# Will this change to a Trainium2 kernel pass its check?

The kernel runs 3 model parts in a row (commandr, nemotron, minicpmd) on the 8 cores of one Trainium2 chip. It is written with Tile and Bass and kept as a source tree under src/, which a build step joins into one file. The check builds it, runs it in the instruction-level simulator with the race detector on, and compares the outputs with a reference. The source before the change passes.

## The change

~~~diff
--- a/src/commandr/loads.py
+++ b/src/commandr/loads.py
@@ -23,10 +23,6 @@
     for m, col in enumerate("kv"):
         L.qkv.w |= {(col, 8 * c + k): load.tile[:, m, k, :] for k in range(8)}
     return [load]
-def rotary(L):
-    t = L.tables.cs
-    rows = [L.ins[k][:, :].rearrange("(i p) e -> p i e", p=P) for k in ("cos", "sin")]
-    return [Load(t, *((t[:, n], rows[n]) for n in (0, 1)))]
 def gate_up(L, g):
     sources = [[_chunk(L.ins[name], c, group_cols(g)) for name in ("w_gate", "w_up")] for c in range(4)]
     loads = [L.fetch(f"w_gu{g}_{c}", *both) for c, both in enumerate(sources)]
--- a/src/commandr/out.py
+++ b/src/commandr/out.py
@@ -1,5 +1,5 @@
 from src.common.base import P
-from src.common.pe import accumulate, copy
+from src.common.pe import accumulate
 from src.common.pipeline import fill_and_empty
 from src.commandr.config import HEADS, PAIRS, SPLIT
 class Output:
@@ -27,14 +27,13 @@
                 into(0, pairs=range(PAIRS - 1), last=False)
                 into(1, pairs=range(PAIRS - 1), last=False)
             return into(n, first=False, heads=(), pairs=(PAIRS - 1,))
-        def empty(n):
-            b = blocks[n]
-            return copy(L, "a", part[:, b.start - c0 : b.stop - c0], banks[n][:, 0 : b.stop - b.start])
-        ns = range(len(blocks))
+        moves = [
+            [("a", part[:, b.start - c0 : b.stop - c0], bank[:, 0 : b.stop - b.start])] for b, bank in zip(blocks, banks)
+        ]
         weights = [first if c1 <= SPLIT else rest for first, rest in self.rows.values()]
         read = [t[:] for t in (L.att.mix, *L.mlp.hid, *weights)]
         fill_and_empty(
-            L, f"out{i}_{c0}", [lambda n=n: fill(n) for n in ns], [[("a", lambda n=n: empty(n))] for n in ns],
+            L, f"out{i}_{c0}", [lambda n=n: fill(n) for n in range(len(blocks))], moves,
             read=read, shared=[part[:]], written=[[bank[:]] for bank in banks],
         )
 
--- a/src/commandr/qkv.py
+++ b/src/commandr/qkv.py
@@ -32,8 +32,8 @@
         swap = L.tables.swap[:].rearrange("p e two -> p (e two)")
         L.pe.matmul(swapped[:, 0:T], lhsT=swap, rhs=raw[:], start=True, stop=True)
         a, b = (L.temps[k].tile(f"rot_{k}_{col}", [P, T], F32) for k in "bc")
-        L.dve.tensor_tensor(a[:], exact, L.tables.table["cos"][:], op=ALU.mult)
-        L.dve.tensor_tensor(b[:], swapped[:, 0:T], L.tables.table["sin"][:], op=ALU.mult)
+        L.dve.tensor_tensor(a[:], exact, L.tables.turned[0][:], op=ALU.mult)
+        L.dve.tensor_tensor(b[:], swapped[:, 0:T], L.tables.turned[1][:], op=ALU.mult)
         head = HEADS if col == "k" else int(col[1])
         L.dve.tensor_tensor(L.att.qkT[:, head, :], a[:], b[:], op=ALU.add)
 
--- a/src/commandr/stages.py
+++ b/src/commandr/stages.py
@@ -25,7 +25,7 @@
     front += loads.w_q(L, 4, 8) + loads.w_kv(L, 0)
     for c in (1, 2, 3):
         front += loads.x_chunk(L, c) + loads.w_q(L, 8 * c, 8 * c + 8) + loads.w_kv(L, c)
-    L.stream.run("front", front + loads.rotary(L) + loads.gate_up(L, 0))
+    L.stream.run("front", front + L.tables.angles.loads() + loads.gate_up(L, 0))
 def project_inputs(L):
     norm, qkv = L.norm, L.qkv
     token_tiles = [slice(0, P), slice(P, 2 * P), slice(2 * P, T + 1)]
--- a/src/commandr/tables.py
+++ b/src/commandr/tables.py
@@ -1,8 +1,8 @@
 from src.common.base import BF16, P
 from src.common.consts import causal
-from src.common.order import unhold
+from src.common.pe import copy, to_columns
+from src.common.rotary import Angles
 from src.commandr.config import CHUNK, HD, MASK_NEG, NT, T
-from src.common.pe import copy, to_columns, transposed
 class Tables:
     def __init__(self, L):
         self.L = L
@@ -10,7 +10,9 @@
         causal(L.nc, self.causal[:], MASK_NEG)
         self.gain_rows = L.scratch.tile("gain_rows", [4, CHUNK])
         self.gain = L.tile("gain", [P, 4, 8], band="early")
-        self.cs = L.tile("cs", [P, 2, NT, HD // 2], band="early")
+        self.angles = Angles(L, "early", P, NT, HD // 2, neighbours=True)
+        self.swap = L.tile("swap", [P, HD // 2, 2], band="early")
+        self.turned = [L.tile(name, [P, T], band="early") for name in ("cosT", "sinT")]
     def transpose_gain(self):
         L = self.L
         out = L.bank("gain", shape=[P, 8, 4])
@@ -18,26 +20,12 @@
         to_columns(L.pe, out, [rows[:, k, :] for k in range(8)], L.const.ident[0:4, 0:4])
         copy(L, "a", self.gain[:].rearrange("p c k -> p k c"), out[:])
     def prepare_rotary(self):
-        L, act = self.L, self.L.act
-        self.swap = L.tile("swap", [P, HD // 2, 2], band="early")
+        L = self.L
         ident = L.const.ident[:].rearrange("p (e two) -> p e two", two=2)
-        self.twice = {k: L.tile(f"twice_{k}", [P, NT, HD // 2, 2], band="early") for k in ("cos", "sin")}
-        even = {}
-        for half, sign in ((0, -1.0), (1, 1.0)):
-            written = {
-                "swap": act.copy(self.swap[:, :, half], ident[:, :, 1 - half]),
-                "cos": act.copy(self.twice["cos"][:, :, :, half], self.cs[:, 0]),
-                "sin": act.mul(self.twice["sin"][:, :, :, half], self.cs[:, 1], sign),
-            }
-            for name, odd in written.items() if half else ():
-                unhold(L.tc, odd, [even[name]], "the even and the odd elements interleave but share no byte")
-            even = written
+        self.angles.double("a")
+        L.act.mul(self.swap[:, :, 0], ident[:, :, 1], -1.0)
+        L.act.copy(self.swap[:, :, 1], ident[:, :, 0])
     def transpose_rotary(self):
-        L = self.L
-        self.table = {}
-        for n, (name, twice) in enumerate(self.twice.items()):
-            table = self.table[name] = L.tile(f"{name}T", [P, T], band="early")
-            blocks = [twice[:, i].rearrange("t e two -> t (e two)") for i in range(NT)]
-            rows = table[:].rearrange("p (i t) -> p i t", i=NT)
-            transposed(L, "a", rows, L.bank("turn", n, [P, NT, P], BF16), blocks)
+        for c, table in enumerate(self.turned):
+            self.angles.by_head_dim("a", c, table[:], self.L.bank("turn", c, [P, NT, P], BF16))
 
--- a/src/common/consts.py
+++ b/src/common/consts.py
@@ -1,6 +1,6 @@
 from concourse import masks
 from src.common.arena import band, nbytes
-from src.common.base import ALU, BF16, F32, P
+from src.common.base import ALU, AX, BF16, F32, P
 class Consts:
     def __init__(self, arena, nc):
         where = band("shared")
@@ -21,4 +21,7 @@
         out=out, in_=out, pattern=[[-1, out.shape[-1]]], compare_op=ALU.not_equal, fill=fill, base=shift,
         channel_multiplier=1,
     )
+def group_sums(L, out, view):
+    with L.nc.allow_low_precision("sums of one-hot rows are exact"):
+        L.dve.tensor_reduce(out, view, AX, ALU.add)
 
--- a/src/common/pe.py
+++ b/src/common/pe.py
@@ -35,6 +35,8 @@
     return transposed(L, engine, dst, out, wide, L.const.ident_f32[0:n, 0:n])
 def to_columns(pe, out, rows, unit):
     side_by_side(pe, [out[:, n] for n in range(len(rows))], [(row, unit) for row in rows])
+def on_all_partitions(L, out, row, at=0):
+    L.mm(out, L.const.ones[at : at + 1, 0 : out.shape[0]], row, start=True)
 def warm(L, count, bank="warm", cols=512, rhs=None):
     acc = L.bank(bank) if isinstance(bank, str) else bank
     rhs = L.const.ones[:, 0:1].to_broadcast([P, cols]) if rhs is None else rhs
--- a/src/common/pipeline.py
+++ b/src/common/pipeline.py
@@ -1,17 +1,18 @@
 from src.common.order import section
+from src.common.pe import copy
 def fill_and_empty(L, name, fills, empties, read=(), shared=(), written=None, again=None):
-    letters = sorted({letter for one in empties for letter, _ in one})
+    letters = sorted({letter for copies in empties for letter, *_ in copies})
     emptied = []
     with section(L, name, ["t", *letters]) as s:
         for n, fill in enumerate(fills):
             filled = s.step("t", fill, emptied[n - again] if again and n >= again else ())
-            emptied.append([s.step(letter, empty, [filled]) for letter, empty in empties[n]])
-            for one in emptied[n]:
-                s.release(one, *(written[n] if written else ()))
+            emptied.append([s.step(one[0], lambda: copy(L, *one), [filled]) for one in empties[n]])
+            for step in emptied[n]:
+                s.release(step, *(written[n] if written else ()))
         s.release(filled, *read)
-        for one in s.last():
-            if one[0] != "t":
-                s.release(one, *shared)
+        for step in s.last():
+            if step[0] != "t":
+                s.release(step, *shared)
 def staggered(count, *stages):
     for n in range(count + max(lag for lag, _ in stages)):
         for lag, run in stages:
--- a/src/common/program.py
+++ b/src/common/program.py
@@ -3,6 +3,7 @@
 from src.common.consts import Consts
 from src.common.exchange import Exchange
 from src.common.order import Signals
+from src.common.pe import as_words
 from src.common.stream import Load, Stream
 class Program:
     def __init__(self, tc, ctx):
@@ -26,6 +27,11 @@
     def open(self, band, dtype=BF16, **shapes):
         for name, shape in shapes.items():
             setattr(self, name, self.tile(name, shape, dtype, band))
+    def zeros(self, band, dtype=BF16, **shapes):
+        self.open(band, dtype, **shapes)
+        for name, shape in shapes.items():
+            tile = getattr(self, name)[:]
+            self.pool.memset(as_words(tile) if dtype == BF16 and shape[-1] % 2 == 0 else tile, 0.0)
     def ring(self, band, size, count):
         return Ring(self.arena, self.plan.bands[band], size, count)
     def bank(self, name, n=0, shape=(P, 512), dtype=F32):
--- /dev/null
+++ b/src/common/rotary.py
@@ -0,0 +1,23 @@
+from src.common.pe import copy, transposed
+from src.common.stream import Load
+class Angles:
+    def __init__(self, L, band, rows, tiles, n, neighbours):
+        self.L, self.rows, self.tiles, self.n, self.neighbours = L, rows, tiles, n, neighbours
+        self.raw = L.tile("angles", [rows, 2, tiles, n], band=band)
+        self.twice = L.tile("angles_twice", [rows, 2, tiles, 2 * n], band=band)
+    def loads(self):
+        sources = [self.L.ins[k].rearrange("(i p) e -> p i e", p=self.rows) for k in ("cos", "sin")]
+        return [Load(self.raw, *((self.raw[:, c], source) for c, source in enumerate(sources)))]
+    def double(self, engine):
+        raw = self.raw[:].rearrange("p c i e -> p (c i) e")
+        if self.neighbours:
+            dst = self.twice[:].rearrange("p c i (e two) -> p (c i) e two", two=2)
+            copy(self.L, engine, dst, raw.unsqueeze(3).to_broadcast(list(dst.shape)))
+        else:
+            dst = self.twice[:].rearrange("p c i (two e) -> p (c i) two e", two=2)
+            copy(self.L, engine, dst, raw.unsqueeze(2).to_broadcast(list(dst.shape)))
+    def by_head_dim(self, engine, which, dst, out):
+        blocks = [self.twice[:, which, i] for i in range(self.tiles)]
+        rows = dst.rearrange("e (i t) -> e i t", i=self.tiles)
+        transposed(self.L, engine, rows, out, blocks, self.L.const.ident[0 : self.rows, 0 : self.rows])
+
--- a/src/minicpmd/keys.py
+++ b/src/minicpmd/keys.py
@@ -22,11 +22,11 @@
             rows = slice(64 * g, 64 * g + 64)
             last = L.pe.transpose(L.banks[b][:, 64 * n : 64 * n + 64], words[rows, :], L.const.ident_f32[rows, rows])
     return last
-def _evacuation(L, i, half, g, bank, engine):
+def _move(L, i, half, g, bank, engine):
     words = L.kt[i][:].rearrange("w t p k -> w t (p k)").bitcast(F32)
     dst = words.rearrange("w (n h j) p -> w h n j p", h=2, j=2)[:, half]
     src = L.banks[bank][:].rearrange("w (n j s) -> w n j s", j=2, s=64)
-    return copy(L, engine, dst[:, :, :, 64 * g : 64 * g + 64], src)
+    return engine, dst[:, :, :, 64 * g : 64 * g + 64], src
 def _open(L, i):
     if L.kt[i] is None:
         L.kt[i] = L.tile(f"kt{i}", [P, ST, P, 2])
@@ -34,14 +34,13 @@
     _open(L, i)
     _transposes(L, i, half, banks)
     for g, bank in enumerate(banks):
-        _evacuation(L, i, half, g, bank, engines[g])
+        copy(L, *_move(L, i, half, g, bank, engines[g]))
 def early_latents(L, i, pairs):
     _open(L, i)
     halves = list(enumerate(pairs))
     fill_and_empty(
         L, f"early_latents{i}", [lambda h=h, banks=banks: _transposes(L, i, h, banks) for h, banks in halves],
-        [[(e, lambda h=h, g=g, b=b, e=e: _evacuation(L, i, h, g, b, e)) for g, (e, b) in enumerate(zip("va", banks))]
-         for h, banks in halves],
+        [[_move(L, i, h, g, bank, "va"[g]) for g, bank in enumerate(banks)] for h, banks in halves],
         shared=[L.kt[i], L.lat[i], L.const.ident_f32, *(L.banks[b] for banks in pairs for b in banks)],
     )
 
--- a/src/minicpmd/tables.py
+++ b/src/minicpmd/tables.py
@@ -1,5 +1,6 @@
-from src.common.base import ALU, AX, BF16, F32, N_CORES, P
-from src.common.pe import accumulate, as_words, copy, in_turn, to_columns, transposes
+from src.common.base import ALU, BF16, F32, N_CORES, P
+from src.common.consts import group_sums
+from src.common.pe import as_words, copy, in_turn, on_all_partitions, to_columns, transposes
 from src.minicpmd.config import B, BL, C, D, H, HE, HL, HQ, KT, KV, ROT, ROW
 from src.minicpmd.loads import ROW_COS, ROW_END, ROW_GC, ROW_SIN
 from src.minicpmd.plan import SHAPES
@@ -17,10 +18,10 @@
     for row in (ROW_COS, ROW_SIN):
         copy(L, "v", L.rows[:, row + 16 : row + 32], L.rows[:, row : row + 16])
     L.rows_everywhere = L.bank("ahead", 1, [P, ROW_END])
-    accumulate(L.pe, L.rows_everywhere[:], [(ones[0:1, :], L.rows[:, 0:ROW_END])])
+    on_all_partitions(L, L.rows_everywhere[:], L.rows[:, 0:ROW_END])
     cols = L.bank("ahead", 0)
     for n, row in enumerate((ROW_COS, ROW_SIN)):
-        accumulate(L.pe, cols[64:96, n : n + 1], [(L.rows[:, row : row + 32], ones[0:1, 0:1])], first=n == 0)
+        L.mm(cols[64:96, n : n + 1], L.rows[:, row : row + 32], ones[0:1, 0:1], start=n == 0)
     cs, nsin, rope = _const(L, "cs", [P, 2], F32), _const(L, "nsin", [P, 1], F32), _const(L, "rope", [P, ROT])
     q = slice(64, 96)
     copy(L, "v", cs[q, :], cols[q, 0:2])
@@ -34,10 +35,9 @@
     mask = _const(L, "mask", [B, N_CORES], F32)
     sel4 = _const(L, "sel4", [B, BL])
     small = ident[0:B, 0:B].rearrange("p (r i) -> p r i", i=BL)
-    v.tensor_reduce(mask[:], small, AX, ALU.add)
-    with L.nc.allow_low_precision("sums of one-hot rows are exact"):
-        v.tensor_reduce(sel4[:], small.rearrange("p r i -> p i r"), AX, ALU.add)
-        v.tensor_reduce(_const(L, "s4", [P, B])[:], ident[:].rearrange("p (g b) -> p b g", g=4), AX, ALU.add)
+    group_sums(L, mask[:], small)
+    group_sums(L, sel4[:], small.rearrange("p r i -> p i r"))
+    group_sums(L, _const(L, "s4", [P, B])[:], ident[:].rearrange("p (g b) -> p b g", g=4))
     copy(L, "v", _const(L, "sel", [B, BL, 64])[:], sel4[:].unsqueeze(2).to_broadcast([B, BL, 64]))
     rows = L.rows_everywhere
     cos, sin = rows[0:B, ROW_COS : ROW_COS + ROT], rows[0:B, ROW_SIN : ROW_SIN + ROT]
--- a/src/nemotron/attention.py
+++ b/src/nemotron/attention.py
@@ -56,13 +56,12 @@
         return self.mix
 def open_heads(L):
     L.heads = [Head(L, h) for h in range(HEADS)]
-    L.v = L.tile("v", [128, 2, 128], band="attend")
-    L.pool.memset(L.v[:], 0.0)
+    L.zeros("attend", v=[128, 2, 128])
 def attention(L, send):
     h0, h1, h2 = L.heads
     gr, rep = {}, []
-    L.rows = L.tile("rows", [128, 3, T], band="attend")
-    L.rstd_bc = L.tile("rstd_bc", [128, T], F32, "attend")
+    L.open("attend", rows=[128, 3, T])
+    L.open("attend", F32, rstd_bc=[128, T])
     fix = lambda h: correct(L, L.z[h][:, 0:T], gr["q"], L.rows[:, h, :])
     busy = lambda: warm(L, 4, "warm_attention", cols=128)
     def tables():
--- a/src/nemotron/config.py
+++ b/src/nemotron/config.py
@@ -15,7 +15,6 @@
 C_COLS = 128
 XB = 2
 XC = KT // XB
-TQ = 24
 ON_ACT = (1, 4, 7, 9, 11)
 N_DVE = 4
 LATE = 4
--- a/src/nemotron/ffn.py
+++ b/src/nemotron/ffn.py
@@ -15,7 +15,7 @@
     for k in range(KT - LATE_UP):
         beside(between, k)
         sums.add([k], ALL)
-    gb = L.gb["up"][:, 0 : 2 * FF_T].rearrange("p (f i) -> p f i", i=2)
+    gb = L.gb_up[:, 0 : 2 * FF_T].rearrange("p (f i) -> p f i", i=2)
     for b in range(5):
         for f in range(b, FF_T, 5):
             sums.add(late, GAINS, [f])
@@ -43,8 +43,6 @@
         self.outs = [self.banks[c % count][:, c // count * 256 : c // count * 256 + T] for c in range(N_CORES)]
         weight = lambda c, k: weights[k][:, c * 128 : (c + 1) * 128]
         self.sums = Contraction(L, self.outs, weight, lambda k: L.hid[k], FF_T, clears=range(count))
-    def _move(self, c, cut=TOKENS):
-        return copy(self.L, in_turn("va", c), self.part[:, c, cut], self.outs[c][:, cut])
     def by_block(self):
         last = DOWN_CUTS[self.g][-2]
         self.sums.add(range(last), TOKENS)
@@ -52,7 +50,7 @@
             cut = slice(a * TH, (a + 1) * TH)
             for c in range(N_CORES):
                 self.sums.add(range(last, FF_T), cut, [c])
-                self._move(c, cut)
+                copy(self.L, in_turn("va", c), self.part[:, c, cut], self.outs[c][:, cut])
             yield cut
     def by_hand(self):
         def fill(c):
@@ -62,7 +60,7 @@
         tiles = range(N_CORES)
         fill_and_empty(
             self.L, f"down{self.g}", [lambda c=c: fill(c) for c in tiles],
-            [[(in_turn("va", c), lambda c=c: self._move(c))] for c in tiles],
+            [[(in_turn("va", c), self.part[:, c, :], self.outs[c])] for c in tiles],
             read=[*self.L.wd[self.g], *self.L.hid], shared=[self.part, *self.banks], again=4,
         )
 
--- a/src/nemotron/loads.py
+++ b/src/nemotron/loads.py
@@ -1,17 +1,15 @@
 from src.common.stream import Load
-from src.nemotron.config import DOWN_CUTS, HEADS, KT, ROT, T, TQ, XB, XC
+from src.nemotron.config import DOWN_CUTS, HEADS, KT, XB, XC
 def vectors(L):
     ins = L.ins
-    L.open("borrowed", b_row=[128, XC * 128], trig=[2 * TQ, T // TQ, ROT])
+    L.zeros("borrowed", b_row=[128, XC * 128])
     L.open("keep", g1=[128, KT], gb2_rows=[KT, 2, 128])
-    L.pool.memset(L.b_row[:], 0.0)
-    angles = [ins[k].rearrange("(q s) f -> q s f", q=TQ) for k in ("cos", "sin")]
     g1 = L.g1[:].rearrange("p (b c) -> p b c", b=XB)
     gb2 = [(L.gb2_rows[:, i, :], ins[k][:].rearrange("(k p) -> k p", p=128)) for i, k in enumerate(("g_m", "b_m"))]
     return [
         Load(L.g1, (g1, ins["g_a"][:].rearrange("(b p c) -> p b c", b=XB, p=128))),
         Load(L.b_row, (L.b_row[0:XB], ins["b_a"][:].rearrange("(b f) -> b f", b=XB))),
-        Load(L.trig, *((L.trig[i * TQ : (i + 1) * TQ], rows) for i, rows in enumerate(angles))),
+        *L.angles.loads(),
         Load(L.gb2_rows, *gb2),
     ]
 def k_q_v(L):
--- a/src/nemotron/norm1.py
+++ b/src/nemotron/norm1.py
@@ -1,14 +1,14 @@
 from src.common.base import ACTF, ALU, AX, F32
 from src.common.norm import Junk, roots_by_log, row_sums, times_gain, variance
-from src.common.pe import copy, scaled_copy, side_by_side, to_columns
+from src.common.pe import copy, on_all_partitions, scaled_copy, side_by_side, to_columns
 from src.nemotron.config import C_COLS, D, EPS, FF_T, KT, N_DVE, ON_ACT, T, TH, XB, XC
 def ones_under(L):
     for x in L.x:
         L.dve.memset(x[TH : TH + 1], 1.0)
 def center_rows(L):
-    c_sum, L.neg_c, L.pos_c = (L.tile(n, [TH, 2], F32, "keep") for n in ("c_sum", "neg_c", "pos_c"))
-    c16 = L.tile("c16", [TH, 2], band="keep")
-    v = L.dve
+    L.open("keep", F32, c_sum=[TH, 2], neg_c=[TH, 2], pos_c=[TH, 2])
+    L.open("keep", c16=[TH, 2])
+    v, c_sum, c16 = L.dve, L.c_sum, L.c16
     v.reduce_sum(out=c_sum[:], in_=L.x[0][0:TH, :, 0:C_COLS], axis=AX)
     v.tensor_scalar(out=c16[:], in0=c_sum[:], scalar1=1.0 / C_COLS, scalar2=None, op0=ALU.mult)
     v.tensor_scalar(out=L.neg_c[:], in0=c16[:], scalar1=-1.0, scalar2=None, op0=ALU.mult)
@@ -45,8 +45,7 @@
             times_gain(L, L.u[:, j0 : j0 + 2, 0:T], tiles, g1f[:, j0 : j0 + 2])
     bias_columns(L)
 def stats(L):
-    L.st = L.tile("st", [TH, 2, N_DVE, 6], F32, "keep")
-    L.ac = L.tile("ac", [TH, 2, 2], F32, "keep")
+    L.open("keep", F32, st=[TH, 2, N_DVE, 6], ac=[TH, 2, 2])
     n_act = D - N_DVE * 512
     junk = Junk(L.tile("junk", [TH, n_act], band="borrowed")[:])
     for i, func in ((0, ACTF.Identity), (1, ACTF.Square)):
@@ -90,8 +89,8 @@
     for k in ks:
         scaled_copy(L, L.rows[:, k], rep[:, 0:T], L.pick[:, k : k + 1])
 def spread_c(L):
-    L.c_bc = L.tile("c_bc", [128, T], F32, "borrowed")
-    out, row = L.bank("c"), L.idc[TH : TH + 1].rearrange("p a t -> p (a t)")
-    L.pe.matmul(out[:, 0:T], lhsT=L.const.ones[TH : TH + 1, :], rhs=row, start=True, stop=True)
+    L.open("borrowed", F32, c_bc=[128, T])
+    out = L.bank("c")
+    on_all_partitions(L, out[:, 0:T], L.idc[TH : TH + 1].rearrange("p a t -> p (a t)"), at=TH)
     copy(L, "a", L.c_bc[:], out[:, 0:T])
 
--- a/src/nemotron/oproj.py
+++ b/src/nemotron/oproj.py
@@ -4,8 +4,7 @@
 from src.common.routes import copy_by_rank
 from src.nemotron.config import HEADS, NO, T, TH
 def copy_own_columns(L):
-    L.x_own = L.tile("x_own", [128, 2, 384], band="borrowed")
-    L.pool.memset(L.x_own[:], 0.0)
+    L.zeros("borrowed", x_own=[128, 2, 384])
     columns = lambda rank: L.x[rank // 4][0:TH, :, 384 * (rank % 4) : 384 * (rank % 4 + 1)]
     copy_by_rank(L, lambda rank: [(L.x_own[0:TH], columns(rank))])
 def project_out(L):
--- a/src/nemotron/qkv.py
+++ b/src/nemotron/qkv.py
@@ -25,26 +25,26 @@
         yield h
 def gain_columns(L, tiles, name):
     for k, z in enumerate(tiles):
-        copy(L, "a", L.gb[name][:, 2 * k : 2 * k + 2], z[:, 192:194])
+        copy(L, "a", getattr(L, f"gb_{name}")[:, 2 * k : 2 * k + 2], z[:, 192:194])
 def gain_rows(L, name):
     rows = L.tile(f"gr_{name}", [128, 1, 128], band="keep")
-    transposed(L, "v", rows[:], L.bank(f"gain_{name}", shape=[128, 1, 128], dtype=BF16), [L.gb[name][:]])
+    transposed(L, "v", rows[:], L.bank(f"gain_{name}", shape=[128, 1, 128], dtype=BF16), [getattr(L, f"gb_{name}")[:]])
     return rows[:, 0]
 def correct(L, z, gr, row):
     return accumulate(L.pe, z, [(gr, row)], first=False)
 def rotate_keys(L):
-    L.kcs = L.tile("kcs", [128, 2, T], band="attend")
+    L.open("attend", kcs=[128, 2, T])
     k = L.kk[:, 0:T].unsqueeze(1).to_broadcast([128, 2, T])
     L.dve.tensor_tensor(out=L.kcs[:], in0=k, in1=L.rope_t[:], op=ALU.mult)
 def rotate_keys_2(L):
     ident, out = L.const.ident, L.bank("k_rot")
-    L.k_rot = L.tile("k_rot", [128, 2, T], band="attend")
+    L.open("attend", k_rot=[128, 2, T])
     for i, mats in enumerate(((ident, L.neg_rot), (L.rot, ident))):
         products = [(mats[m][:], L.kcs[:, m, :]) for m in range(2)]
         accumulate(L.pe, out[:, i * T : (i + 1) * T], products, first=i == 0)
     scaled_copy(L, L.k_rot[:].rearrange("p a t -> p (a t)"), out[:, 0 : 2 * T], SCORE_SCALE)
 def values(L):
-    L.vt = L.tile("vt", [128, T], band="attend")
+    L.open("attend", vt=[128, T])
     L.dve.tensor_tensor(out=L.vt[:], in0=L.zv[:, 0:T], in1=L.rstd_bc[:], op=ALU.mult)
 def values_2(L):
     out = L.bank("v_t", shape=[128, 2, 128], dtype=BF16)
--- a/src/nemotron/stages.py
+++ b/src/nemotron/stages.py
@@ -12,7 +12,7 @@
 from src.nemotron.oproj import copy_own_columns, project_out, send_x2
 from src.nemotron.plan import make_plan
 from src.nemotron.qkv import ALL, open_k
-from src.nemotron.tables import double_angles, make_selections, make_tables, rope_columns
+from src.nemotron.tables import double_angles, make_tables, open_angles, rope_columns
 def open_layer(program, ins, out):
     L = Layer(program, "nemotron", ins, out, make_plan())
     L.wu, L.wd = {}, {}
@@ -20,9 +20,9 @@
     return L
 def prepare(L):
     ones_under(L)
+    open_angles(L)
     L.stream.run("vectors", loads.vectors(L))
     make_tables(L)
-    make_selections(L)
 def first_norm(L):
     L.act.preload_act_table_set("natural_log_exp_and_others")
     center_rows(L)
--- a/src/nemotron/tables.py
+++ b/src/nemotron/tables.py
@@ -1,59 +1,43 @@
-from src.common.base import ALU, AX, BF16, F32, N_CORES
-from src.common.consts import causal, diagonal
-from src.nemotron.config import FF_T, MASKED, ROT, T, TH, TQ
+from src.common.base import ALU, BF16, F32, N_CORES
+from src.common.consts import causal, diagonal, group_sums
+from src.common.rotary import Angles
+from src.nemotron.config import FF_T, MASKED, ROT, T, TH
+SQUARE = [128, 128]
 def make_tables(L):
     pool, ident = L.pool, L.const.ident
-    L.idc = L.tile("idc", [TH + 1, 2, TH], band="keep")
+    L.open("keep", idc=[TH + 1, 2, TH], mask=[128, 2, TH])
     for a in range(2):
         pool.tensor_copy(L.idc[0:TH, a, :], ident[0:TH, 0:TH])
-    L.gb = {k: L.tile(f"gb_{k}", [128, 128], band="keep") for k in ("k", "q", "v", "up")}
-    L.cols = L.tile("cols", [128, 2, 128], band="keep")
-    L.diag = L.tile("diag", [128, 2, TH], band="keep")
-    for t in (*L.gb.values(), L.cols, L.diag):
-        pool.memset(t[:], 0.0)
-    L.mask = L.tile("mask", [128, 2, TH], band="keep")
     causal(L.nc, L.mask[:], MASKED)
-    L.rot, L.neg_rot = (L.tile(n, [128, 128], band="keep") for n in ("rot", "neg_rot"))
+    L.zeros("keep", gb_k=SQUARE, gb_q=SQUARE, gb_v=SQUARE, gb_up=SQUARE, cols=[128, 2, 128], diag=[128, 2, TH])
+    L.zeros("keep", rot=SQUARE, neg_rot=SQUARE)
     for t, hi, lo in ((L.rot, -1.0, 1.0), (L.neg_rot, 1.0, -1.0)):
-        pool.memset(t[:], 0.0)
         diagonal(L.nc, t[0:ROT, :], ROT, hi)
         diagonal(L.nc, t[ROT : 2 * ROT, :], 0, lo)
-    L.unit_cols = L.tile("unit_cols", [128, 2, 128], band="keep")
-    pool.memset(L.unit_cols[:], 0.0)
+    L.zeros("keep", unit_cols=[128, 2, 128])
     for i in range(2):
         pool.memset(L.unit_cols[:, i, i : i + 1], 1.0)
-def make_selections(L):
-    ident = L.const.ident
-    L.pick = L.tile("pick", [128, FF_T], F32, "keep")
-    L.dve.reduce_sum(out=L.pick[:], in_=ident[:, 0 : 2 * FF_T].rearrange("p (k q) -> p k q", q=2), axis=AX)
+    L.open("keep", F32, pick=[128, FF_T])
+    group_sums(L, L.pick[:], ident[:, 0 : 2 * FF_T].rearrange("p (k q) -> p k q", q=2))
     n = 2 * N_CORES
-    L.parity = L.tile("parity", [n, 2], F32, "keep")
-    L.odd_even = L.tile("odd_even", [n, 2], band="keep")
-    L.dve.reduce_sum(out=L.parity[:], in_=ident[0:n, 0:n].rearrange("p (k q) -> p q k", q=2), axis=AX)
-    L.pool.tensor_copy(L.odd_even[:], L.parity[:])
+    L.open("keep", odd_even=[n, 2])
+    group_sums(L, L.odd_even[:], ident[0:n, 0:n].rearrange("p (k q) -> p q k", q=2))
+def open_angles(L):
+    L.angles = Angles(L, "borrowed", TH, T // TH, ROT, neighbours=False)
 def double_angles(L):
-    L.trig2 = L.tile("trig2", [2 * TQ, T // TQ, 2, ROT], band="borrowed")
-    L.pool.tensor_copy(L.trig2[:], L.trig[:].unsqueeze(2).to_broadcast([2 * TQ, T // TQ, 2, ROT]))
-    L.rope_base = L.tile("rope_base", [128, 2, T], band="attend")
+    L.angles.double("p")
+    L.open("attend", rope_base=[128, 2, T])
     L.pool.memset(L.rope_base[64:128, 0, :], 1.0)
     L.pool.memset(L.rope_base[64:128, 1, :], 0.0)
 def rope_columns(L):
-    tabs = L.bank("angles")
-    out = tabs[0 : 2 * ROT, 0 : 2 * T].rearrange("p (i q s) -> p i q s", i=2, q=TQ)
-    for s in range(T // TQ):
-        L.pe.matmul(
-            out[:, :, :, s], lhsT=L.trig2[:, s].rearrange("p k f -> p (k f)"), rhs=L.const.ident[0 : 2 * TQ, 0 : 2 * TQ],
-            start=s == 0, stop=True, skip_group_check=True,
-        )
-    L.act.copy(out=L.rope_base[0 : 2 * ROT].rearrange("p a t -> p (a t)"), in_=tabs[0 : 2 * ROT, 0 : 2 * T])
+    out = L.bank("angles", shape=[2 * ROT, 2, T // TH, TH], dtype=BF16)
+    for c in range(2):
+        L.angles.by_head_dim("a", c, L.rope_base[0 : 2 * ROT, c, :], out[:, c])
 def norm1_tables(L):
     L.rstd_ps = L.bank("rstd")
     for a in range(2):
-        L.pe.matmul(
-            L.rstd_ps[:, a * TH : (a + 1) * TH], lhsT=L.const.ones[:], rhs=L.diag[:, a, :], start=a == 0, stop=True,
-            skip_group_check=True,
-        )
-    L.rope_t = L.tile("rope_t", [128, 2, T], band="attend")
+        L.mm(L.rstd_ps[:, a * TH : (a + 1) * TH], L.const.ones[:], L.diag[:, a, :], start=a == 0)
+    L.open("attend", rope_t=[128, 2, T])
     rstd = L.rstd_ps[:, 0:T].unsqueeze(1).to_broadcast([128, 2, T])
     L.dve.tensor_tensor(out=L.rope_t[:], in0=rstd, in1=L.rope_base[:], op=ALU.mult)
 
~~~

## Review

The diff replaces tiles cs and twice with Angles, drops the unhold in prepare_rotary and rewrites fill_and_empty. Which lines of src name the Tables methods, the bands, the pipeline helper, the turn bank and unhold?

~~~text
$ grep -rnE 'prepare_rotary|transpose_rotary|unhold|fill_and_empty|"early"|\btables\.|"turn"|early=|Tables\(|def (copy|transposed|accumulate|mm|step|release|section|tile|bank|as_words)\b' src
src/nemotron/norm1.py:36:        ps = L.bank("turn", pair)
src/nemotron/plan.py:8:    "c_row": 6, "turn": (0, 1, 2, 3, 4, 5, 6), "bias": 7, "angles": 3, "rstd": 3, "rep1": 0,
src/nemotron/ffn.py:3:from src.common.pipeline import beside, fill_and_empty, run_out, staggered
src/nemotron/ffn.py:63:        fill_and_empty(
src/nemotron/qkv.py:20:    yield "early"
src/commandr/stages.py:17:    L.scratch = L.ring("early", 2 * CHUNK, 4)
src/commandr/stages.py:19:    L.tables, L.norm = Tables(L), Norm(L)
src/commandr/stages.py:34:    L.tables.transpose_gain()
src/commandr/stages.py:85:                L.tables.prepare_rotary()
src/commandr/stages.py:96:            L.tables.transpose_rotary()
src/commandr/norm.py:28:        out = self.pt[i, c] = L.bank("turn", turn, [P, 8, P], BF16)
src/commandr/norm.py:33:        times_gain(self.L, out, self.pt.pop((i, c))[:], self.L.tables.gain[:, c, :])
src/commandr/norm.py:35:        copy(self.L, "a", self.hT[:, :, T], self.L.tables.gain[:].rearrange("p c k -> p (c k)"))
src/commandr/norm.py:49:            out, rows = L.bank("turn", n, [P, NT, P]), dst[:].rearrange("p (i t) -> p i t", i=NT)
src/commandr/tables.py:3:from src.common.order import unhold
src/commandr/tables.py:9:        self.causal = L.tile("causal", [P, P], band="early")
src/commandr/tables.py:12:        self.gain = L.tile("gain", [P, 4, 8], band="early")
src/commandr/tables.py:13:        self.cs = L.tile("cs", [P, 2, NT, HD // 2], band="early")
src/commandr/tables.py:20:    def prepare_rotary(self):
src/commandr/tables.py:22:        self.swap = L.tile("swap", [P, HD // 2, 2], band="early")
src/commandr/tables.py:24:        self.twice = {k: L.tile(f"twice_{k}", [P, NT, HD // 2, 2], band="early") for k in ("cos", "sin")}
src/commandr/tables.py:33:                unhold(L.tc, odd, [even[name]], "the even and the odd elements interleave but share no byte")
src/commandr/tables.py:35:    def transpose_rotary(self):
src/commandr/tables.py:39:            table = self.table[name] = L.tile(f"{name}T", [P, T], band="early")
src/commandr/tables.py:42:            transposed(L, "a", rows, L.bank("turn", n, [P, NT, P], BF16), blocks)
src/commandr/plan.py:14:    "warm": 1, "gain": 0, "turn": (6, 7), "qkv": (0, 1, 2, 3, 4, 5), "pT": 5, "mix": 4, "gate": (0, 2), "up": (1, 3),
src/commandr/plan.py:27:    bands = {"until_out": small.cut(9 * KIB), "small": small, "early": band("low", 0, EARLY)}
src/commandr/attention.py:9:        self.qkT = L.tile("qkT", [P, HEADS + 1, T], band="early")
src/commandr/attention.py:10:        self.v = L.tile("v", [P, NT, HD], band="early")
src/commandr/attention.py:12:        self.neg, self.row = L.ring("early", 4, 4), L.ring("early", 4, 4)
src/commandr/attention.py:13:        self.p, self.pT = L.ring("early", 2 * T, 4), L.ring("early", 2 * T, 3)
src/commandr/attention.py:17:        s = L.bank("turn", n)[:, 0:w]
src/commandr/attention.py:20:        L.dve.tensor_tensor(s[:, w - P :], s[:, w - P :], L.tables.causal[:], op=ALU.add)
src/commandr/loads.py:8:    rows = L.tables.gain_rows
src/commandr/loads.py:27:    t = L.tables.cs
src/commandr/qkv.py:7:        self.raw = L.ring("early", 2 * T, 3)
src/commandr/qkv.py:27:        transposed(L, "a", L.att.v[:], L.bank("turn", 0, [P, NT, P], BF16), blocks)
src/commandr/qkv.py:31:        swapped = L.bank("turn", turn)
src/commandr/qkv.py:32:        swap = L.tables.swap[:].rearrange("p e two -> p (e two)")
src/commandr/qkv.py:35:        L.dve.tensor_tensor(a[:], exact, L.tables.table["cos"][:], op=ALU.mult)
(64 lines in all)
~~~

The grep placed cs, swap, twice and the cosT and sinT tables in the early band of src/commandr/plan.py:27. The diff now opens angles, angles_twice, swap and both tables at construction. How large is the band, what may share it, and which banks are assigned?

~~~text
$ cat -n src/commandr/plan.py | sed -n '1,60p'
1	from src.common.arena import START, Plan, band
2	from src.commandr.config import CHUNK, HEADS, KT, NT, PAIRS, QC, SPLIT, T
3	KIB = 1024
4	HCOLS = T + 2
5	EARLY = 26848
6	HT = START["low"] + EARLY
7	RX = START["middle"]
8	RA = RX + 24 * KIB
9	RB = RA + 48 * KIB
10	RC = RB + 32 * KIB
11	ROW = 8 * KIB
12	assert HT + KT * HCOLS * 2 <= RX and RB + 2 * ROW == START["high"]
13	BANKS = {
14	    "warm": 1, "gain": 0, "turn": (6, 7), "qkv": (0, 1, 2, 3, 4, 5), "pT": 5, "mix": 4, "gate": (0, 2), "up": (1, 3),
15	    "out": (4, 5, 6, 7, 2, 3, 0, 1),
16	}
17	def make_plan():
18	    at = {"hT": HT}
19	    at |= {f"x{c}_{i}": RX + (c * NT + i) * CHUNK * 2 for c in range(4) for i in range(NT)}
20	    at |= {f"w_q{k}": RB + k * QC * 2 for k in range(0, KT, 4)}
21	    at |= {f"w_kv{c}": RC + c * 4 * KIB for c in range(4)}
22	    for g, (base, size) in enumerate(((RA, 12 * KIB), (RB, ROW), (RC, ROW))):
23	        at |= {f"w_gu{g}_{c}": base + c * size for c in range(4)}
24	    for n, row in enumerate([f"w_o{h}" for h in range(HEADS)] + [f"w_down{j}" for j in range(PAIRS)]):
25	        at |= {row: RX + n * ROW, row + "+": RX + n * ROW + 2 * SPLIT}
26	    small, low, high = band("small"), band("low"), band("high")
27	    bands = {"until_out": small.cut(9 * KIB), "small": small, "early": band("low", 0, EARLY)}
28	    bands |= {"part": low.cut(ROW), "between": low.cut(10 * KIB), "recv": low.cut(2 * ROW)}
29	    bands |= {"x_next": high.cut(12 * KIB), "out": high}
30	    return Plan(at, bands, BANKS)
~~~

The grep showed Tables constructed at src/commandr/stages.py:19, prepare_rotary run at line 85 and transpose_rotary at line 96. In what order do those lines stand against the other early tiles and the q, k and v work?

~~~text
$ cat -n src/commandr/stages.py | sed -n '1,80p'
1	from src.common.base import P
2	from src.common.pe import warm
3	from src.common.program import Layer
4	from src.commandr import loads
5	from src.commandr.attention import Attention
6	from src.commandr.config import (
7	    ATTENTION_AT, CHUNK, EVERYTHING, FINISH_QKV, HEADS, NT, PAIR_GROUPS, PAIRS, PAIRS_WITH_ATTENTION, QKV_COLS, T,
8	)
9	from src.commandr.mlp import MLP
10	from src.commandr.norm import Norm
11	from src.commandr.out import Output
12	from src.commandr.plan import make_plan
13	from src.commandr.qkv import QKV
14	from src.commandr.tables import Tables
15	def open_layer(program, ins, out):
16	    L = Layer(program, "commandr", ins, out, make_plan())
17	    L.scratch = L.ring("early", 2 * CHUNK, 4)
18	    L.temps = {x: L.ring("until_out", 4 * T, 1) for x in "abc"}
19	    L.tables, L.norm = Tables(L), Norm(L)
20	    L.qkv, L.mlp, L.output, L.att = QKV(L), MLP(L), Output(L), Attention(L)
21	    return L
22	def load_front(L):
23	    L.stream.run("gain", loads.gain(L), queue=L.nc.scalar)
24	    front = loads.x_chunk(L, 0, [0]) + loads.x_chunk(L, 0, [1]) + loads.w_q(L, 0, 4) + loads.x_chunk(L, 0, [2])
25	    front += loads.w_q(L, 4, 8) + loads.w_kv(L, 0)
26	    for c in (1, 2, 3):
27	        front += loads.x_chunk(L, c) + loads.w_q(L, 8 * c, 8 * c + 8) + loads.w_kv(L, c)
28	    L.stream.run("front", front + loads.rotary(L) + loads.gate_up(L, 0))
29	def project_inputs(L):
30	    norm, qkv = L.norm, L.qkv
31	    token_tiles = [slice(0, P), slice(P, 2 * P), slice(2 * P, T + 1)]
32	    warm(L, 10)
33	    norm.pivot_on_scalar(1)
34	    L.tables.transpose_gain()
35	    norm.gain_column()
36	    norm.pivot_on_vector(0)
37	    norm.centre(0, 0)
38	    norm.transpose(0, 0, 0)
39	    warm(L, 3)
40	    norm.pivot_on_scalar(2)
41	    norm.centre(1, 0)
42	    norm.transpose(1, 0, 1)
43	    norm.scale_by_gain(0, 0)
44	    norm.scale_by_gain(1, 0)
45	    norm.centre(2, 0)
46	    warm(L, 1)
47	    qkv.project(QKV_COLS[2:], token_tiles[0], range(0, 4))
48	    norm.transpose(2, 0, 0)
49	    norm.scale_by_gain(2, 0)
50	    for i in range(NT):
51	        norm.moments(i, 0)
52	    qkv.project(QKV_COLS[2:], token_tiles[1], range(0, 4))
53	    qkv.project(QKV_COLS[2:], token_tiles[2], range(0, 4))
54	    for i in range(NT):
55	        norm.centre(i, 1)
56	    qkv.project(QKV_COLS[2:], EVERYTHING, range(4, 8))
57	    qkv.project(QKV_COLS[:1], token_tiles[0], range(0, 1))
58	    qkv.project(QKV_COLS[:1], slice(P, T + 1), range(0, 1))
59	    qkv.project(QKV_COLS[:1], EVERYTHING, range(1, 8))
60	    norm.transpose(0, 1, 1)
61	    norm.scale_by_gain(0, 1)
62	    qkv.project(QKV_COLS[1:2], slice(0, 2 * P), range(0, 8))
63	    norm.transpose(1, 1, 0)
64	    norm.scale_by_gain(1, 1)
65	    qkv.project(QKV_COLS[1:2], token_tiles[2], range(0, 8))
66	    norm.transpose(2, 1, 1)
67	    norm.scale_by_gain(2, 1)
68	    for c in (1, 2, 3):
69	        kts = range(8 * c, 8 * c + 8)
70	        for i in range(NT):
71	            norm.moments(i, c)
72	            if c < 3:
73	                norm.centre(i, c + 1)
74	        order = QKV_COLS if c == 3 else QKV_COLS[2:] + QKV_COLS[:2]
75	        if c == 1:
76	            qkv.project(order[:2], slice(0, 2 * P), kts)
77	        for n, col in enumerate(order):
78	            qkv.project([col], token_tiles[2] if c == 1 and n < 2 else EVERYTHING, kts)
79	            if c < 3 and n in (1, 2, 4):
80	                i = (1, 2, 4).index(n)
~~~

Stages lines 17 to 28 open the tables before Attention, with the rotary load last but gate_up in stream front; plan.py:27-28 lets part and between begin again at the low band that early also covers. How do lines 80 to 140 order prepare_rotary, transpose_rotary, rotation and output?

~~~text
$ cat -n src/commandr/stages.py | sed -n '80,140p'
80	                i = (1, 2, 4).index(n)
81	                norm.transpose(i, c + 1, i + c)
82	                norm.scale_by_gain(i, c + 1)
83	            if c == 3 and n == 0:
84	                norm.finish()
85	                L.tables.prepare_rotary()
86	            if c == 3 and n == 3:
87	                norm.broadcast()
88	                qkv.evacuate("k")
89	            if c == 3 and n == 4:
90	                qkv.evacuate("v")
91	def _finish_qkv(L, q):
92	    for step, col in FINISH_QKV.get(q, ()):
93	        if step == "evacuate":
94	            L.qkv.evacuate(col)
95	        elif step == "rotary":
96	            L.tables.transpose_rotary()
97	        elif col == "v":
98	            L.qkv.transpose_v()
99	        else:
100	            L.qkv.rotate(col, q // 2)
101	def load_middle(L):
102	    heads = sum((loads.w_o(L, h) for h in range(HEADS - 1)), [])
103	    L.stream.run("middle", heads + loads.gate_up(L, 1) + loads.gate_up(L, 2))
104	    loads.residual(L)
105	def hidden_and_attention(L):
106	    assert len(ATTENTION_AT) == HEADS * NT + 4, "one slot per attention step"
107	    attention = L.att.steps()
108	    for j in range(PAIRS):
109	        if j < PAIRS_WITH_ATTENTION:
110	            sums = L.mlp.open_pair(j)
111	            for q in range(16):
112	                sums.add(range(2 * q, 2 * q + 2), EVERYTHING)
113	                if j == 0:
114	                    _finish_qkv(L, q)
115	                if (j, q) in ATTENTION_AT:
116	                    next(attention, None)
117	            L.mlp.activation(j, sums)
118	        else:
119	            L.mlp.pair(j)
120	        if j == PAIR_GROUPS[0][-1]:
121	            L.stream.run("output0", loads.w_o(L, HEADS - 1) + loads.w_down(L, 0) + loads.w_down(L, 1))
122	        if j == PAIR_GROUPS[1][-1]:
123	            L.stream.run("output1", loads.w_down(L, 2))
~~~

Lines 83-97 and 113-114 showed prepare_rotary after norm.finish and transpose_rotary during pair 0, before output work. The import of unhold and section in the diff points to src/common/order.py. How do unhold, section, step and release order the two swap writes and the fill_and_empty lambdas?

~~~text
$ cat -n src/common/order.py | sed -n '1,80p'
1	from contextlib import contextmanager
2	from concourse import mybir
3	ENGINES = {"t": "tensor", "v": "vector", "a": "scalar", "p": "gpsimd"}
4	SYNC = mybir.DependencyInfo(mybir.DependencyClass.Sync, mybir.DependencyReason.DATA)
5	def hold(tc, inst, after, reason):
6	    tc.add_manual_dep(inst, after.ins.name, SYNC, reason=reason)
7	def unhold(tc, inst, others, reason):
8	    for other in others:
9	        tc.declare_no_dep(inst.ins, other.ins, reason=reason)
10	    return inst
11	class Signals:
12	    def __init__(self, tc, sets=2, size=3):
13	        self.turn = 0
14	        self.sets = [[tc.alloc_semaphore(f"signal{s}{n}") for n in range(size)] for s in range(sets)]
15	    def take(self, count):
16	        self.turn += 1
17	        return self.sets[self.turn % len(self.sets)][:count]
18	class Section:
19	    def __init__(self, L, letters):
20	        self.nc, self.done = L.nc, {}
21	        self.sem = dict(zip(letters, L.signals.take(len(letters))))
22	        self.count = dict.fromkeys(letters, 0)
23	    def step(self, letter, run, after=()):
24	        for other, value in after:
25	            getattr(self.nc, ENGINES[letter]).wait_ge(self.sem[other], value)
26	        return self.mark(letter, run())
27	    def mark(self, letter, inst):
28	        inst.then_inc(self.sem[letter], 1)
29	        self.count[letter] += 1
30	        return letter, self.count[letter]
31	    def release(self, step, *tiles):
32	        letter, value = step
33	        self.done.setdefault((self.sem[letter], value), []).extend(tiles)
34	    def last(self):
35	        return list(self.count.items())
36	@contextmanager
37	def section(L, name, letters):
38	    one = Section(L, letters)
39	    with L.tc.tile_critical(name=name, done=one.done):
40	        yield one
41	        for step in one.last():
42	            one.release(step)
~~~

order.py:23-30 showed that step runs its callable at once and needs a returned instruction, so a late-bound lambda still sees its own loop variable; unhold only calls declare_no_dep for each pair. The diff calls copy, transposed and as_words in src/common/pe.py. What do they return, and which start flags do the transposes set?

~~~text
$ cat -n src/common/pe.py | sed -n '1,64p'
1	from src.common.base import ACTF, F32, P
2	def accumulate(pe, out, products, first=True, last=True):
3	    for n, (lhsT, rhs) in enumerate(products):
4	        matmul = pe.matmul(
5	            out, lhsT=lhsT, rhs=rhs, start=first and n == 0, stop=last and n == len(products) - 1,
6	            skip_group_check=True,
7	        )
8	    return matmul
9	class Contraction:
10	    def __init__(self, L, outs, lhs, rhs, count, clears=None):
11	        self.pe, self.outs, self.lhs, self.rhs, self.count = L.pe, outs, lhs, rhs, count
12	        self.clears = range(len(outs)) if clears is None else clears
13	    def add(self, tiles, cols, outs=None):
14	        last = {}
15	        for k in tiles:
16	            for o in range(len(self.outs)) if outs is None else outs:
17	                last[o] = self.pe.matmul(
18	                    self.outs[o][:, cols], lhsT=self.lhs(o, k), rhs=self.rhs(k)[:, cols],
19	                    start=k == 0 and not cols.start and o in self.clears, stop=k == self.count - 1,
20	                    skip_group_check=True,
21	                )
22	        return last
23	def side_by_side(pe, outs, products):
24	    for n, (out, (lhsT, rhs)) in enumerate(zip(outs, products)):
25	        pe.matmul(out, lhsT=lhsT, rhs=rhs, start=n == 0, stop=True, skip_group_check=True)
26	def transposes(pe, out, blocks, ident):
27	    for n, block in enumerate(blocks):
28	        pe.transpose(out[:, n], block, ident)
29	def transposed(L, engine, dst, out, blocks, ident=None):
30	    transposes(L.pe, out, blocks, L.const.ident[:] if ident is None else ident)
31	    return copy(L, engine, dst, out)
32	def spread(L, engine, dst, out, columns):
33	    n = columns[0].shape[0]
34	    wide = [column.to_broadcast([n, out.shape[0]]) for column in columns]
35	    return transposed(L, engine, dst, out, wide, L.const.ident_f32[0:n, 0:n])
36	def to_columns(pe, out, rows, unit):
37	    side_by_side(pe, [out[:, n] for n in range(len(rows))], [(row, unit) for row in rows])
38	def warm(L, count, bank="warm", cols=512, rhs=None):
39	    acc = L.bank(bank) if isinstance(bank, str) else bank
40	    rhs = L.const.ones[:, 0:1].to_broadcast([P, cols]) if rhs is None else rhs
41	    return [
42	        L.nc.tensor.matmul(acc[:, 0:cols], lhsT=L.const.ones[:], rhs=rhs, start=True, stop=True, skip_group_check=True)
43	        for _ in range(count)
44	    ]
45	def as_words(ap):
46	    return ap.bitcast(F32)
47	def copy(L, engine, dst, src):
48	    if engine == "a":
49	        return L.nc.scalar.copy(dst, src)
50	    return (L.nc.vector if engine == "v" else L.nc.gpsimd).tensor_copy(dst, src)
51	def scaled_copy(L, dst, src, scale):
52	    return L.nc.scalar.activation(dst, src, ACTF.Copy, scale=scale)
53	def in_turn(engines, n):
54	    return engines[n % len(engines)]
~~~

src/common/pe.py:26-31 and 47-50 showed transposes calling pe.transpose with an ident argument and no start flag, transposed returning its copy, and copy returning its instruction for letters a, v and any other; as_words at line 46 returns a bitcast view. The plan imports START, Plan and band from src/common/arena.py. Which lines there decide placement, sharing and dtype of a tile or ring?

~~~text
$ grep -rnE '^.+$' src/common/arena.py
1:from src.common.base import BF16, F32, P
2:SIZES = {"shared": 1024, "small": 20992, "low": 51552, "middle": 90112, "high": 49152}
3:START = {name: sum(list(SIZES.values())[:n]) for n, name in enumerate(SIZES)}
4:TOP = sum(SIZES.values())
5:GRAIN = 32
6:BANK = 2048
7:def nbytes(shape, dtype=BF16):
8:    size = 2 if dtype == BF16 else 4
9:    for n in shape[1:]:
10:        size *= n
11:    return -(-size // GRAIN) * GRAIN
12:class Band:
13:    def __init__(self, start, size):
14:        self.start, self.end, self.free = start, start + size, start
15:    def take(self, size):
16:        at = self.free
17:        self.free += -(-size // GRAIN) * GRAIN
18:        assert self.free <= self.end, f"bytes {self.start} .. {self.end} are full: {self.free}"
19:        return at
20:    def cut(self, size):
21:        return Band(self.take(size), size)
22:    def over(self):
23:        return Band(self.start, self.end - self.start)
24:def band(name, skip=0, size=None):
25:    return Band(START[name] + skip, SIZES[name] - skip if size is None else size)
26:class Ring:
27:    def __init__(self, arena, where, size, count):
28:        self.pool, self.count, self.at = arena.sbuf, count, where.take(count * nbytes([P, size // 2]))
29:    def tile(self, name, shape, dtype=BF16):
30:        return self.pool.tile(shape, dtype, name=name, tag=f"ring{self.at}", bufs=self.count, offset=self.at)
31:class Arena:
32:    def __init__(self, sbuf, psum):
33:        self.sbuf, self.psum = sbuf, psum
34:    def tile(self, name, shape, at, dtype=BF16):
35:        assert at + nbytes(shape, dtype) <= TOP, name
36:        return self.sbuf.tile(shape, dtype, name=name, offset=at)
37:    def bank(self, k, name, shape=(P, 512), dtype=F32):
38:        return self.psum.tile(list(shape), dtype, name=name, offset=BANK * k)
39:class Plan:
40:    def __init__(self, at, bands, banks):
(41 lines in all)
~~~

arena.py:34-36 places a tile at a fixed offset in one pool, and arena.py does not define mm. stages.py:15-21 opens the tables in open_layer, whose caller was not shown. Does src/schedule.py call open_layer while another layer still uses those bytes?

~~~text
$ cat -n src/schedule.py | sed -n '1,64p'
1	from src.commandr import stages as commandr
2	from src.commandr.collect import Collect
3	from src.minicpmd import loads as minicpmd_loads
4	from src.minicpmd import stages as minicpmd
5	from src.minicpmd.config import B
6	from src.minicpmd.ffn import store as store_minicpmd
7	from src.nemotron import loads as nemotron_loads
8	from src.nemotron import stages as nemotron
9	from src.nemotron.config import UP_FIRST
10	from src.nemotron.finish import open_outputs
11	from src.nemotron.finish import store as store_nemotron
12	def run(program, ins, outs):
13	    exchange, stream = program.exchange, program.stream
14	    c = commandr.open_layer(program, ins, outs[0])
15	    n = nemotron.open_layer(program, ins, outs[1])
16	    m = minicpmd.open_layer(program, ins, outs[2])
17	    commandr.load_front(c)
18	    commandr.project_inputs(c)
19	    commandr.load_middle(c)
20	    commandr.hidden_and_attention(c)
21	    collect = Collect(c, n.x)
22	    nemotron.prepare(n)
23	    last = [step for step in collect.steps if step.i == 2]
24	    with exchange.block("output", collect.sems, collect.outs):
25	        for before, step in zip([None, *collect.steps], collect.steps):
26	            collect.compute(step)
27	            if before and before not in last:
28	                collect.finish(before)
29	        collect.store_next()
30	        stream.run("projections", nemotron_loads.k_q_v(n))
31	        stream.run("first", nemotron_loads.out_proj(n) + nemotron_loads.up_proj(n, UP_FIRST))
32	        nemotron.first_norm(n)
33	        for step in last:
34	            collect.finish(step)
35	        collect.to_root()
36	    collect.store_rest()
37	    nemotron.attend(n)
38	    nemotron.project_and_share(n)
39	    nemotron.hidden(n)
40	    stream.run("front", minicpmd_loads.front(m))
41	    m.x = m.tile("x", [B, 3072])
42	    received = (*open_outputs(n), m.x, *minicpmd.received(m))
43	    with exchange.block("sums", nemotron.SUM_SEMS + minicpmd.SEMS, received):
44	        def beside_last_exchange():
45	            stream.run("cache", minicpmd_loads.cache(m), exchange.sends_into(n.recv[2]))
46	            minicpmd.prepare(m)
47	        nemotron.down_and_sum(n, beside_last_exchange, m.x, B)
48	        minicpmd.open_banks(m)
49	        store_nemotron(n)
50	        stream.run("gate_up", minicpmd_loads.gate_up(m))
51	        minicpmd.queries(m)
52	        minicpmd.keys(m)
53	        minicpmd.attention(m)
54	        minicpmd.output_projection(m)
55	        minicpmd.feed_forward(m)
56	    store_minicpmd(m)
~~~

schedule.py:14 opens the commandr tables first, so no earlier layer is beneath them, but nemotron.prepare at line 22 opens borrowed tiles before collect.compute. The diff moves raw and twice ahead of b_row there. Where does src/nemotron/plan.py place borrowed, keep and attend, and over which fixed tiles?

~~~text
$ cat -n src/nemotron/plan.py | sed -n '1,60p'
1	from src.common.arena import START, Plan, band
2	from src.nemotron.config import DOWN_CUTS, FF_T, HEADS, UP_FIRST, UP_SECOND, UP_THIRD
3	ROW = 8192
4	UP_AT = ROW - 4608
5	DOWN = 18432
6	KEEP = 7296
7	BANKS = {
8	    "c_row": 6, "turn": (0, 1, 2, 3, 4, 5, 6), "bias": 7, "angles": 3, "rstd": 3, "rep1": 0,
9	    "k": 7, "q": (5, 6, 4), "v": 2, "gain_k": 1, "gain_q": 7, "gain_v": 3, "k_rot": 2, "v_t": 3,
10	    "scores": (1, 0, 7), "mixed": (5, 6, 3), "warm_attention": 2, "c": 4, "gains2": 3, "x2": (3, 4, 6), "sums": 5,
11	    "warm_out": 7,
12	    "up": (0, 1, 2, 5, 6), "totals": 7, "rep2": 4, "gain_up": 3, "warm_up": 6,
13	    "down0": (3, 4, 7, 0), "down1": (2, 5, 6, 1), "down2": (3, 4, 7, 0, 2, 5, 6, 1),
14	    "residual": (2, 5), "reduce": (6, 1, 2, 5, 3, 4), "warm_down": 7,
15	}
16	def make_plan():
17	    low, middle, high, small = (START[k] for k in ("low", "middle", "high", "small"))
18	    qkv = ["wk0", "wk1", *(f"wq{k}" for k in range(6)), "wv0", "wv1"]
19	    at = {name: middle + ROW * n for n, name in enumerate(qkv)}
20	    at |= {f"x2_all{n}": middle + ROW * n for n in range(3)}
21	    at |= {"rows2": middle + 3 * ROW} | {f"relu{n}": middle + 4 * ROW + 768 * n for n in range(3)}
22	    row = 0
23	    for n, lo, hi in UP_FIRST + UP_SECOND + UP_THIRD:
24	        at[f"wu{n}_{lo}"] = middle + ROW * row + UP_AT
25	        row += hi - lo == 2
26	    at |= {"wu0_4": middle + 10 * ROW, "wu0_5": low + 2 * DOWN + 9984}
27	    for g, start in enumerate((high + 12288, high + 12288 + DOWN, low)):
28	        at |= {f"wd{g}{lo}": start + 2048 * lo for lo in DOWN_CUTS[g][:-1]}
29	    at |= {f"wo{h}": low + DOWN + 6144 * h for h in range(HEADS)}
30	    for n in range(3):
31	        at |= {f"part{n}": low + DOWN + 3072 * n, f"recv{n}": low + DOWN + 3072 * (3 + n)}
32	        at[f"mix_all{n}"] = high + 3072 * n
33	    at |= {"every": high, "u": low + 2 * DOWN, "h2": low + 2 * DOWN, "x0": high, "x1": high + 6144}
34	    keep = band("small", 0, KEEP)
35	    attend = band("small", KEEP)
36	    late = attend.over()
37	    borrowed = band("low", 8192, DOWN - 8192)
38	    at |= {f"hid{f}": late.take(384) for f in range(FF_T)}
39	    return Plan(at, {"keep": keep, "attend": attend, "late": late, "borrowed": borrowed}, BANKS)
~~~

nemotron/plan.py:37 puts borrowed at bytes 8192 to 18432 of low, the range that plan.py:28 of commandr cuts as between, after part of 8192; keep is small from 0. Whether anything lies there at prepare is still open. The diff adds zeros and calls mm and open: what do src/common/program.py's definitions take and do?

~~~text
$ cat -n src/common/program.py | sed -n '1,60p'
1	from src.common.arena import Arena, Ring, nbytes
2	from src.common.base import BF16, F32, P
3	from src.common.consts import Consts
4	from src.common.exchange import Exchange
5	from src.common.order import Signals
6	from src.common.stream import Load, Stream
7	class Program:
8	    def __init__(self, tc, ctx):
9	        self.tc, self.nc = tc, tc.nc
10	        sbuf = ctx.enter_context(tc.sbuf_pool(name="sbuf", bufs=1))
11	        psum = ctx.enter_context(tc.psum_pool(name="psum", bufs=1))
12	        ctx.enter_context(tc.manual_schedule())
13	        self.arena = Arena(sbuf, psum)
14	        self.stream, self.signals, self.exchange = Stream(tc), Signals(tc), Exchange(tc)
15	        self.const = Consts(self.arena, tc.nc)
16	class Layer:
17	    def __init__(self, program, name, ins, out, plan):
18	        self.tc, self.nc, self.arena = program.tc, program.nc, program.arena
19	        self.stream, self.signals, self.exchange = program.stream, program.signals, program.exchange
20	        self.const, self.plan, self.out = program.const, plan, out
21	        self.ins = {k.removeprefix(name + "_"): v for k, v in ins.items() if k.startswith(name + "_")}
22	        self.pe, self.act, self.dve, self.pool = self.nc.tensor, self.nc.scalar, self.nc.vector, self.nc.gpsimd
23	    def tile(self, name, shape, dtype=BF16, band=None):
24	        at = self.plan.at[name] if band is None else self.plan.bands[band].take(nbytes(shape, dtype))
25	        return self.arena.tile(name, shape, at, dtype)
26	    def open(self, band, dtype=BF16, **shapes):
27	        for name, shape in shapes.items():
28	            setattr(self, name, self.tile(name, shape, dtype, band))
29	    def ring(self, band, size, count):
30	        return Ring(self.arena, self.plan.bands[band], size, count)
31	    def bank(self, name, n=0, shape=(P, 512), dtype=F32):
32	        banks = self.plan.banks[name]
33	        return self.arena.bank(banks[n % len(banks)] if isinstance(banks, tuple) else banks, f"{name}{n}", shape, dtype)
34	    def fetch(self, name, *sources, band=None, row=None):
35	        shape = list(sources[0].shape)
36	        if len(sources) == 1:
37	            tile = self.tile(name, shape, band=band)
38	            return Load(tile, (tile[:], sources[0]), row=row)
39	        tile = self.tile(name, [shape[0], len(sources), *shape[1:]], band=band)
40	        return Load(tile, *((tile[:, n], source) for n, source in enumerate(sources)), row=row)
41	    def mm(self, out, lhsT, rhs, start=False):
42	        return self.pe.matmul(out, lhsT=lhsT, rhs=rhs, start=start, stop=True, skip_group_check=True)
~~~

program.py:23-42 showed tile taking band bytes in call order and mm as one matmul with stop set; zeros is not defined elsewhere there. Still open is who lies in between, part and until_out when nemotron.prepare opens borrowed and keep. Which src lines use those bands, and which still use a removed name such as trig, gb, table or parity?

~~~text
$ grep -rnE '"between"|"part"|"recv"|until_out|"borrowed"|L\.gb\b|L\.trig|\bTQ\b|parity|tables\.(table|cs|twice)|make_selections|double_angles\(|rope_columns\(|[( ]copy\(L, "a", part|band="small"' src
src/nemotron/stages.py:15:from src.nemotron.tables import double_angles, make_selections, make_tables, rope_columns
src/nemotron/stages.py:25:    make_selections(L)
src/nemotron/stages.py:30:    double_angles(L)
src/nemotron/stages.py:34:    rope_columns(L)
src/nemotron/stages.py:48:    L.part = L.tile("part", [2 * N_CORES, 2, T], band="keep")
src/nemotron/norm1.py:51:    junk = Junk(L.tile("junk", [TH, n_act], band="borrowed")[:])
src/nemotron/norm1.py:93:    L.c_bc = L.tile("c_bc", [128, T], F32, "borrowed")
src/nemotron/config.py:18:TQ = 24
src/nemotron/tables.py:3:from src.nemotron.config import FF_T, MASKED, ROT, T, TH, TQ
src/nemotron/tables.py:9:    L.gb = {k: L.tile(f"gb_{k}", [128, 128], band="keep") for k in ("k", "q", "v", "up")}
src/nemotron/tables.py:12:    for t in (*L.gb.values(), L.cols, L.diag):
src/nemotron/tables.py:25:def make_selections(L):
src/nemotron/tables.py:30:    L.parity = L.tile("parity", [n, 2], F32, "keep")
src/nemotron/tables.py:32:    L.dve.reduce_sum(out=L.parity[:], in_=ident[0:n, 0:n].rearrange("p (k q) -> p q k", q=2), axis=AX)
src/nemotron/tables.py:33:    L.pool.tensor_copy(L.odd_even[:], L.parity[:])
src/nemotron/tables.py:34:def double_angles(L):
src/nemotron/tables.py:35:    L.trig2 = L.tile("trig2", [2 * TQ, T // TQ, 2, ROT], band="borrowed")
src/nemotron/tables.py:36:    L.pool.tensor_copy(L.trig2[:], L.trig[:].unsqueeze(2).to_broadcast([2 * TQ, T // TQ, 2, ROT]))
src/nemotron/tables.py:40:def rope_columns(L):
src/nemotron/tables.py:42:    out = tabs[0 : 2 * ROT, 0 : 2 * T].rearrange("p (i q s) -> p i q s", i=2, q=TQ)
src/nemotron/tables.py:43:    for s in range(T // TQ):
src/nemotron/tables.py:45:            out[:, :, :, s], lhsT=L.trig2[:, s].rearrange("p k f -> p (k f)"), rhs=L.const.ident[0 : 2 * TQ, 0 : 2 * TQ],
src/nemotron/plan.py:39:    return Plan(at, {"keep": keep, "attend": attend, "late": late, "borrowed": borrowed}, BANKS)
src/nemotron/attention.py:19:        self.mix = L.tile(f"mix{h}", [128, T], band="borrowed")
src/nemotron/ffn.py:18:    gb = L.gb["up"][:, 0 : 2 * FF_T].rearrange("p (f i) -> p f i", i=2)
src/nemotron/loads.py:2:from src.nemotron.config import DOWN_CUTS, HEADS, KT, ROT, T, TQ, XB, XC
src/nemotron/loads.py:5:    L.open("borrowed", b_row=[128, XC * 128], trig=[2 * TQ, T // TQ, ROT])
src/nemotron/loads.py:8:    angles = [ins[k].rearrange("(q s) f -> q s f", q=TQ) for k in ("cos", "sin")]
src/nemotron/loads.py:14:        Load(L.trig, *((L.trig[i * TQ : (i + 1) * TQ], rows) for i, rows in enumerate(angles))),
src/nemotron/qkv.py:28:        copy(L, "a", L.gb[name][:, 2 * k : 2 * k + 2], z[:, 192:194])
src/nemotron/qkv.py:31:    transposed(L, "v", rows[:], L.bank(f"gain_{name}", shape=[128, 1, 128], dtype=BF16), [L.gb[name][:]])
src/nemotron/oproj.py:7:    L.x_own = L.tile("x_own", [128, 2, 384], band="borrowed")
src/commandr/stages.py:18:    L.temps = {x: L.ring("until_out", 4 * T, 1) for x in "abc"}
src/commandr/norm.py:10:        self.minus_d, self.rstd, self.rstd_q = (L.tile(n, [P, T], F32, "until_out") for n in ("minus_d", "rstd", "rstd_q"))
src/commandr/mlp.py:8:        self.hid = [L.tile(f"hid{j}", [P, T], band="small") for j in range(PAIRS)]
src/commandr/plan.py:27:    bands = {"until_out": small.cut(9 * KIB), "small": small, "early": band("low", 0, EARLY)}
src/commandr/plan.py:28:    bands |= {"part": low.cut(ROW), "between": low.cut(10 * KIB), "recv": low.cut(2 * ROW)}
src/commandr/collect.py:17:        part = L.plan.bands["part"]
src/commandr/collect.py:24:            self.recv[s] = L.tile(f"recv{name}", [P, N_CORES, s.n], band="out" if s.i == 2 else "recv")
src/commandr/attention.py:11:        self.mix = L.tile("mix", [P, HEADS, T], band="small")
(48 lines in all)
~~~

Those 40 of 48 lines show mix and hid in small after until_out, and each L.gb and trig line shown is edited by the diff; no shown commandr line opens between. Open: by_head_dim writes the second half of nemotron's angles bank while the scalar copy may read the first. Does lib treat a transpose as touching a whole PSUM bank?

~~~text
$ grep -rnE 'zero_region|pending_zero|is_transpose|zero region|same (PSUM )?bank|bank_(conflict|collision)' lib/concourse
(library or docs, not printed)
~~~

The lib lines list is_transpose fields in stubs and do not show whether a transpose touches a whole PSUM bank, so that hazard stays open. Also unread are imports left in files such as src/commandr/out.py, and the library's overlap rule. Does the check on the changed kernel agree with the likely pass?

## Verdict

1. Both layers now use Angles. Command-R's minus sign moves from the sine table to swap; column 2e gives minus raw element 2e+1, as the old product did, so the values agree.
2. Steps: order.py:23-30 calls run inside step, before the loop variable changes; pe.py:47-50 returns the instruction. The lambda is late-bound but is called while its variable still holds its own copy, and each step still increments its letter once.
3. Dropping unhold removes a declared non-dependency (order.py:7-10). The swap writes stay in order on the scalar engine, so this can add a wait but likely no cycle.
4. Bytes: schedule.py:14 opens the commandr tables first. The old and new table tiles have equal sums, so early likely still fits its 26848 bytes. Nemotron's borrowed (plan.py:37) starts at low+8192, over early; prepare opens it at schedule.py:22, after hidden_and_attention at line 20. Keep ends at 7296, inside until_out's 9 KiB; mix and hid lie in small after it. That the pool waits for overlapped readers is likely, not read.
5. Rotary order is unchanged: prepare_rotary at stages.py:85, transpose_rotary at line 96.
6. The risk that weighs most: rope_columns now transposes twice into bank 3 with a scalar copy between. The halves share no byte, but whether a transpose touches the whole bank was not shown. It stays open, as do unread imports; both are weighed as unlikely to fire.

Forecast: passes.

## The check

~~~text
tile_stack_commandr_nemotron_minicpmd.py: 50 modules, 2583 lines
Relative error of output 0 in the simulator: 4.200e-03
Relative error of output 1 in the simulator: 7.811e-03
Relative error of output 2 in the simulator: 8.590e-03
1 passed
~~~

## What the pass rests on

The changed kernel passed, with output errors from 4.200e-03 to 8.590e-03, so the answer holds, though the run does not show why. The diff rewrote fill_and_empty so each copy is given as a tuple and made in a lambda that step runs. Which wait orders each copy after its fill, and which lines hold it in src/common/pipeline.py?

~~~text
$ cat -n src/common/pipeline.py | sed -n '1,40p'
1	from src.common.order import section
2	from src.common.pe import copy
3	def fill_and_empty(L, name, fills, empties, read=(), shared=(), written=None, again=None):
4	    letters = sorted({letter for copies in empties for letter, *_ in copies})
5	    emptied = []
6	    with section(L, name, ["t", *letters]) as s:
7	        for n, fill in enumerate(fills):
8	            filled = s.step("t", fill, emptied[n - again] if again and n >= again else ())
9	            emptied.append([s.step(one[0], lambda: copy(L, *one), [filled]) for one in empties[n]])
10	            for step in emptied[n]:
11	                s.release(step, *(written[n] if written else ()))
12	        s.release(filled, *read)
13	        for step in s.last():
14	            if step[0] != "t":
15	                s.release(step, *shared)
16	def staggered(count, *stages):
17	    for n in range(count + max(lag for lag, _ in stages)):
18	        for lag, run in stages:
19	            if 0 <= n - lag < count:
20	                run(n - lag)
21	        yield
22	def run_out(steps):
23	    for _ in steps:
24	        pass
25	def beside(table, place):
26	    for at, run in table:
27	        if at == place:
28	            run()
~~~

pipeline.py:9 passes [filled] to step as the one listed wait of each copy on its fill. order.py:39 opens the section through tile_critical. Does lib/concourse/tile.py define tile_critical so that it orders accesses inside the section itself, and what does it say of entry and of done?

~~~text
$ grep -rnE 'def tile_critical|critical|uninitialized|potentially conflicting' lib/concourse/tile.py
(library or docs, not printed)
~~~

The lines of lib/concourse/tile.py mention critical sections and show no def tile_critical, so entry and done stay unanswered. The definition may be in a stub or another file of that library. Where is tile_critical defined?

~~~text
$ grep -rnE tile_critical lib/concourse
(library or docs, not printed)
~~~

The stub file lib/concourse/tile_rust.pyi declares tile_critical at line 849, with related notes at 673, 823 and 829. What does the declaration at line 849 say of the accesses inside a body, and of done?

~~~text
$ cat -n lib/concourse/tile_rust.pyi | sed -n '845,912p'
(library or docs, not printed)
~~~

The stub lists name, done and other parameters of tile_critical but no rule for accesses inside a body, so whether the section orders them by itself was not shown. This patch removes the one wait at pipeline.py:9. Does the changed kernel still pass when a copy no longer waits for its fill?

In pipeline.py line 9 each copy step waits, through order.py lines 24-25, for the tensor engine's semaphore to reach the count its fill marked. Line 9 was rewritten by the change, and the copies of out.py, of early_latents in keys.py and of by_hand in nemotron ffn.py pass through it. Without that wait the scalar or vector engine likely reads a PSUM bank before the matmuls have written it, so the run should fail on a read of bytes not yet written through that tile, or on a race between the matmuls and the copy.

~~~diff
--- a/src/common/pipeline.py
+++ b/src/common/pipeline.py
@@ -6,7 +6,7 @@
     with section(L, name, ["t", *letters]) as s:
         for n, fill in enumerate(fills):
             filled = s.step("t", fill, emptied[n - again] if again and n >= again else ())
-            emptied.append([s.step(one[0], lambda: copy(L, *one), [filled]) for one in empties[n]])
+            emptied.append([s.step(one[0], lambda: copy(L, *one)) for one in empties[n]])
             for step in emptied[n]:
                 s.release(step, *(written[n] if written else ()))
         s.release(filled, *read)
~~~

The build likely succeeds and the run fails in a copy out of a PSUM bank, most likely with the uninitialized or potentially conflicting message, otherwise with RaceCondition between a matmul and that copy.

~~~text
tile_stack_commandr_nemotron_minicpmd.py: 50 modules, 2583 lines
E   concourse.bass_interp.WorkerRaceCondition: Worker process crashed during simulation: 1 (exit code 1), 2 (exit code 1), 3 (exit code 1), 4 (exit code 1), 5 (exit code 1), 6 (exit code 1), 7 (exit code 1), 8 (exit code 1)
E   Worker 1 raised bass_rust.PsumBankConflict: PSUM bank conflict (core 0): Activation READ(out0_1773) and the earlier PE WRITE(out0_1773) both use PSUM bank 4, partitions 0-31, and nothing orders them: the earlier instruction is PE instruction #1602 and engine Activation is only synchronized with PE instructions through #1592. Two engines may not access one 2048-byte PSUM bank within the same 32-partition quadrant at the same time, reads included and whether or not their bytes overlap (here partitions 0-127 on PE and 0-127 on Activation): the bank is one single-ported RAM per partition and the hardware does not arbitrate. On trn2 the NEFF runs to completion and NRT reports TRAINIUM_NC_ERROR_TYPE_PSUM_COLLISION (NRT_EXEC_COMPLETED_WITH_ERR, code 1004), a colliding read can return corrupted data and a colliding Activation or DVE write is mostly dropped; measured for every pairing of a PE write, an Activation read or write and a DVE read or write in one block, clean across quadrants and across banks. Order the two with a semaphore wait, or put them on different banks. (neuron-cc's sch
E   Prior Instruction I-1787 :  PE Matmult wait:S[load11]>=64 out=[dt.float32@out0_1773_set:[[512, 128], [1, 512]]] in=[dt.bfloat16@w_down5_1488_set:[[1536, 128], [1, 512]], dt.bfloat16@hid5_140_set:[[384, 128], [1, 128]]] start_tensor_calc=False stop_tensor_calc=False tile_size=(128, 128) tile_position=(0, 0)  layer=timed_kernel
E   Current Instruction I-1799 : ACT TensorCopy wait:S[load0]>=16 out=[dt.bfloat16@part0_0_1681_set:[[1536, 128], [1, 512]]] in=[dt.float32@out0_1773_set:[[512, 128], [1, 512]]]  update:S[signal01]++1 layer=timed_kernel
E   Prior WRITE AP: PhysicalAccessPattern(ap=[[512, 128], [1, 512]], offset=0, dtype=dt.float32, dynamic_ap_info=None, memref='out0_1773', memsetref='out0_1773_set', shape_register=None, bass_ap=None)
E   Current READ AP: PhysicalAccessPattern(ap=[[512, 128], [1, 512]], offset=0, dtype=dt.float32, dynamic_ap_info=None, memref='out0_1773', memsetref='out0_1773_set', shape_register=None, bass_ap=None)
E   Prior Instruction Traceback:
E     File "test_sim_stack_commandr_nemotron_minicpmd.py", line 1161, in test_tile_stack_commandr_nemotron_minicpmd
E       _rtest()
E     File "test_sim_stack_commandr_nemotron_minicpmd.py", line 867, in test_tile_stack_commandr_nemotron_minicpmd
E       _ret = tile_stack_commandr_nemotron_minicpmd_kernel(tc, ins, outs)
E     File "src/main.py:12, in tile_stack_commandr_nemotron_minicpmd_kernel
E       schedule__run(common_program__Program(tc, ctx), ins, outs)
E     File "src/schedule.py:26, in schedule__run
E       collect.compute(step)
E     File "src/commandr/collect.py:37, in compute
E       L.output.partial_sums(s.i, s.c0, s.c1, part, hold=s is self.steps[0])
E     File "src/commandr/out.py:35, in partial_sums
E       common_pipeline__fill_and_empty(
E     File "src/common/pipeline.py:8, in common_pipeline__fill_and_empty
E       filled = s.step("t", fill, emptied[n - again] if again and n >= again else ())
E     File "src/common/order.py:26, in step
E       return self.mark(letter, run())
E     File "src/commandr/out.py:36, in <lambda>
E       L, f"out{i}_{c0}", [lambda n=n: fill(n) for n in range(len(blocks))], moves,
E     File "src/commandr/out.py:27, in fill
E       into(0, pairs=range(commandr_config__PAIRS - 1), last=False)
E     File "src/commandr/out.py:22, in into
E       return common_pe__accumulate(L.pe, banks[n][:, 0:width], self._products(i, blocks[n], **parts), first, last)
E     File "src/common/pe.py:4, in common_pe__accumulate
E       matmul = pe.matmul(
E   Current Instruction Traceback:
E     File "test_sim_stack_commandr_nemotron_minicpmd.py", line 1161, in test_tile_stack_commandr_nemotron_minicpmd
E       _rtest()
E     File "test_sim_stack_commandr_nemotron_minicpmd.py", line 867, in test_tile_stack_commandr_nemotron_minicpmd
E       _ret = tile_stack_commandr_nemotron_minicpmd_kernel(tc, ins, outs)
E     File "src/main.py:12, in tile_stack_commandr_nemotron_minicpmd_kernel
E       schedule__run(common_program__Program(tc, ctx), ins, outs)
E     File "src/schedule.py:26, in schedule__run
E       collect.compute(step)
...
E       emptied.append([s.step(one[0], lambda: common_pe__copy(L, *one)) for one in empties[n]])
E     File "src/common/pe.py:51, in common_pe__copy
E       return L.nc.scalar.copy(dst, src)
E   (The other workers' errors are in this exception's `raised`, and on stderr.)
1 failed
~~~

## Why

The changed kernel passed. In src/common/pipeline.py each copy is now given as a tuple, but step in src/common/order.py still makes the copying engine wait until the tensor engine's semaphore reaches the count its fill marked, and then calls the lambda at once. With [filled] removed, the run failed in commandr's out0: worker 1 raised PsumBankConflict, since an Activation read and an earlier PE write, made in the fill, both used PSUM bank 4 with nothing ordering them. That run bears out the wait; neither run isolates the Angles tiles, swap's sign, the dropped unhold or nemotron's angles bank.

In these runs the copies made through fill_and_empty held with the wait on their fill, which stood before the change too, and the copy out of out0 failed without it.

Read before the verdict: src/commandr/plan.py:1-60, src/commandr/stages.py:1-80, src/commandr/stages.py:80-140, src/common/order.py:1-80, src/common/pe.py:1-64, src/schedule.py:1-64, src/nemotron/plan.py:1-60, src/common/program.py:1-60.
